# Will this change to a Trainium2 kernel pass its check?

The kernel runs 3 model parts in a row (mamba780, stable3, mt5d) on the 8 cores of one Trainium2 chip. It is written with Tile and Bass and kept as a source tree under src/, which a build step joins into one file. The check builds it, runs it in the instruction-level simulator with the race detector on, and compares the outputs with a reference. The source before the change passes.

## The change

~~~diff
--- a/src/schedule.py
+++ b/src/schedule.py
@@ -32,9 +32,8 @@
         m_load.weights(g, m, ins, at, at.pid)
         s_load.cache(g, s.k, ins["stable3_k_past"], range(1))
         s_vectors = g.stream.vectors("s_vectors", nc.sync, s_load.vectors(s, ins))
-        s_load.cache(g, s.k, ins["stable3_k_past"], range(1, 6))
-        s_load.cache(g, s.k, ins["stable3_k_past"], range(6, 12), (0, 384, 640))
-        s_load.projections(g, s, ins, range(5))
+        s_load.cache(g, s.k, ins["stable3_k_past"], range(1, 12))
+        s_load.projections(g, s, ins)
         switch(g, LOG_EXP)
         at.ready = consts.build(g)
         at.cleared = links.clear(g, m)
@@ -69,7 +68,7 @@
     x.gather(m.y0[:], m.y[:], "R p c -> S p R c")
     nc.gpsimd.dma_start(out=by_core(outs[0][:, :]), in_=m.y0[:])
     with g.section("turn b"):
-        turns.turn("ADADADADADADAD")
+        turns.turn("ADADADADADA")
 def stable(g, m, s, t, at, x, ins, outs, turns):
     nc = g.nc
     with g.section("attention"):
@@ -98,7 +97,8 @@
         scores.rows(g, s, at, 0, scored[0])
         scores.scores(g, s, at, 1)
         scored.append(at.scored)
-        scores.scores(g, s, at, 2)
+        turns.turn("AAA")
+        scores.scores(g, s, at, 2, turns.free)
         softmax.powers(g, s, at, 0)
         scores.rows(g, s, at, 1, scored[1])
         softmax.weights(g, s, at, 0)
--- a/src/stable3/load.py
+++ b/src/stable3/load.py
@@ -8,22 +8,17 @@
         for s in range(2):
             loads.append((p.turn, p.turn[:, i, c.ROT * s:c.ROT * (s + 1)], get(name)[0:1, :].to_broadcast([c.B, c.ROT])))
     return loads
-def projections(g, p, ins, groups):
-    tickets = {}
-    for i in groups:
-        tile, tickets[i] = p.w[i], []
+def projections(g, p, ins):
+    for i, tile in enumerate(p.w):
         for j, name in enumerate(("w_q", "w_k", "w_v")):
             rows = ins["stable3_" + name].rearrange("(p k) c -> p k c", k=c.KT)[:, c.GROUP * i:c.GROUP * (i + 1), :]
-            tickets[i].append(g.stream.load(tile, tile[:, j], rows, run=256))
-    return tickets
-def cache(g, tiles, source, loads=range(2 * c.PAIRS // c.IN_TILE), cuts=(0, c.ROW)):
+            g.stream.load(tile, tile[:, j], rows, run=256)
+def cache(g, tiles, source, loads=range(2 * c.PAIRS // c.IN_TILE)):
     tickets = []
     for first in (c.IN_LOAD * i for i in loads):
         tile, at = tiles[first // c.IN_TILE][:].rearrange("p (m x) -> p m x", x=c.ROW), first % c.IN_TILE
         rows = source[2 * first:2 * (first + c.IN_LOAD)].rearrange("(m q) h (hi lo) e -> (q h hi) m (lo e)", q=2, lo=c.LOW)
-        for a, b in zip(cuts, cuts[1:]):
-            ticket = g.stream.load(tiles[first // c.IN_TILE], tile[:, at:at + c.IN_LOAD, a:b], rows[:, :, a:b])
-        tickets.append(ticket)
+        tickets.append(g.stream.load(tiles[first // c.IN_TILE], tile[:, at:at + c.IN_LOAD, :], rows))
     return tickets
 def head_weights(g, p, ins, pid):
     rows = ins["stable3_w_o"].rearrange("(k p) c -> p k c", p=c.HEAD)
--- a/src/stable3/scores.py
+++ b/src/stable3/scores.py
@@ -1,8 +1,8 @@
 from src.stable3 import config as c
-def scores(g, p, at, n):
+def scores(g, p, at, n, turned=()):
     nc, pe, dve = g.nc, g.pe, g.dve
     banks = g.arena.pairs[n % 2]
-    for ready in at.qb.values():
+    for ready in [*at.qb.values(), *turned]:
         nc.tensor.wait_ge(*ready)
     if n == 1:
         nc.tensor.wait_ge(g.act.sem, at.k_raw)
~~~

## Review

The change moves turns between the sections, merges cache loads and adds a wait in scores. What order do the lines of src/schedule.py give to loads and turns?

~~~text
$ cat -n src/schedule.py | sed -n '1,80p'
1	from types import SimpleNamespace
2	from concourse import mybir
3	import concourse.bass as bass
4	from src.common import consts
5	from src.common.clock import warm
6	from src.common.tables import EXP_TANH, LOG_EXP, switch
7	from src.mamba780 import conv, decay, finish, gate, links, mix
8	from src.mamba780 import load as m_load
9	from src.mamba780 import norm as m_norm
10	from src.mt5d import add_out, cross_attention, forward, own_attention, prepare, source
11	from src.mt5d import load as t_load
12	from src.mt5d import norm as t_norm
13	from src.stable3 import config as sc
14	from src.stable3 import keys, masks, out, project, queries, scores, softmax, values
15	from src.stable3 import load as s_load
16	from src.stable3 import norm as s_norm
17	Engine = mybir.EngineType
18	ORDERED = {Engine.PE, Engine.Activation, Engine.DVE, Engine.Pool}
19	INT32 = mybir.dt.int32
20	def by_core(columns):
21	    return columns.rearrange("t (r c) -> t r c", r=8)
22	def mamba(g, m, s, t, at, x, ins, outs, turns):
23	    nc = g.nc
24	    with g.section("mamba in"):
25	        at.x = g.stream.vectors("m_x", nc.scalar, [(m.x, m.x[:], ins["mamba780_x"][:, :])])
26	        at.early = g.stream.vectors("m_early", nc.scalar, m_load.early(m, ins))
27	        at.rows = g.stream.vectors("rows", nc.scalar, g.vectors.loads)
28	        at.pid = nc.sync.partition_id()
29	        at.late = g.stream.vectors("m_late", nc.sync, m_load.late(m, ins, at.pid))
30	        at.w_pair = g.stream.vectors("m_pair", nc.sync, m_load.pair(m, ins))
31	        m_load.gate(g, m, ins, at)
32	        m_load.weights(g, m, ins, at, at.pid)
33	        s_load.cache(g, s.k, ins["stable3_k_past"], range(1))
34	        s_vectors = g.stream.vectors("s_vectors", nc.sync, s_load.vectors(s, ins))
35	        s_load.cache(g, s.k, ins["stable3_k_past"], range(1, 6))
36	        s_load.cache(g, s.k, ins["stable3_k_past"], range(6, 12), (0, 384, 640))
37	        s_load.projections(g, s, ins, range(5))
38	        switch(g, LOG_EXP)
39	        at.ready = consts.build(g)
40	        at.cleared = links.clear(g, m)
41	        queries.clear(g, s)
42	        masks.masks(g, s, at)
43	        s_norm.constants(g, s, s_vectors)
44	        conv.diagonals(g, m, at, range(3, 5), at.early, 7)
45	        m_norm.norm(g, m, at)
46	        decay.steps(g, m, at)
47	        warm(g, 5, 4)
48	        switch(g, EXP_TANH)
49	        conv.diagonals(g, m, at, range(0, 3), at.late, 6)
50	        at.pair = conv.conv(g, m, at, m.w_pair, at.w_pair, (3, 2), (4, 5))
51	        decay.fade(g, m, at)
52	        at.vectors = g.vectors.turn(g, at.rows, 7)
53	        gate.gate(g, m, at)
54	        links.links(g, m, at)
55	        conv.skips(g, m, at)
56	        at.val = conv.conv(g, m, at, m.w_val, at.w_val, (0, 3), (6, 7))
57	        warm(g, 5, 5)
58	        links.weighted(g, m, at)
59	        warm(g, 5, 3)
60	        mix.mix(g, m, at)
61	        warm(g, 5, 3)
62	        mix.parts(g, m, at)
63	        switch(g, LOG_EXP)
64	    x.deal(m.every[:].bitcast(INT32), m.mine[:].bitcast(INT32), "R p S c -> S p R c")
65	    with g.section("turn a"):
66	        turns.turn("ADADADADADADADAD")
67	    with g.section("mamba out"):
68	        finish.finish(g, m, at)
69	    x.gather(m.y0[:], m.y[:], "R p c -> S p R c")
70	    nc.gpsimd.dma_start(out=by_core(outs[0][:, :]), in_=m.y0[:])
71	    with g.section("turn b"):
72	        turns.turn("ADADADADADADAD")
73	def stable(g, m, s, t, at, x, ins, outs, turns):
74	    nc = g.nc
75	    with g.section("attention"):
76	        own = s_load.residual(g, s, m.y0, nc.gpsimd.partition_id())
77	        s_norm.stats(g, s, at, m.y0)
78	        warm(g, 2, 14, m.y0)
79	        s_norm.norm(g, s, at, m.y0)
80	        warm(g, 2, 6)
~~~

Lines 64 to 72 print turn a with 16 letters and turn b with 14 in the source before the change; cache loads and projections stand at lines 33 to 37. What follows the scores calls?

~~~text
$ cat -n src/schedule.py | sed -n '80,159p'
80	        warm(g, 2, 6)
81	        project.project(g, s, at)
82	        v_loads = s_load.cache(g, s.v, ins["stable3_v_past"], range(8))
83	        nc.sync.wait_ge(*own)
84	        nc.sync.wait_ge(g.pe.sem, at.h_read)
85	        v_loads += s_load.cache(g, s.v, ins["stable3_v_past"], range(8, 12))
86	        s_load.head_weights(g, s, ins, at.pid)
87	        for names, tiles in ((("w_q", "w_k", "w_v"), (t.wq, t.wk, t.wv)), (("w_ck", "w_cv", "w_cq"), (t.wck, t.wcv, t.wcq))):
88	            t_load.heads(g, ins, at.pid, names, tiles)
89	        s_load.rest_weights(g, s, ins, at.pid)
90	        values.clear(g, s, at)
91	        project.turn(g, s, at)
92	        project.product(g, s, at)
93	        queries.queries(g, s, at)
94	        scores.scores(g, s, at, 0)
95	        scored = [at.scored]
96	        project.spread(g, s, at)
97	        softmax.new_scores(g, s, at)
98	        scores.rows(g, s, at, 0, scored[0])
99	        scores.scores(g, s, at, 1)
100	        scored.append(at.scored)
101	        scores.scores(g, s, at, 2)
102	        softmax.powers(g, s, at, 0)
103	        scores.rows(g, s, at, 1, scored[1])
104	        softmax.weights(g, s, at, 0)
105	        softmax.powers(g, s, at, 1)
106	        scores.rows(g, s, at, 2, at.scored)
107	        softmax.weights(g, s, at, 1)
108	        softmax.powers(g, s, at, 2)
109	        softmax.weights(g, s, at, 2)
110	        nc.sync.wait_ge(g.pe.sem, at.scored)
111	        t_load.rows(g, ins, "mem", t.mem)
112	        values.values(g, s, at, v_loads, 0)
113	        values.values(g, s, at, v_loads, 1)
114	        values.new_weights(g, s, at)
115	        values.values(g, s, at, v_loads, 2)
116	        values.finish(g, s, at)
117	    x.gather(s.every[:, :32 * sc.B].rearrange("p (r h b) -> p r h b", r=8, h=sc.HEADS), s.mix[:], "R p h b -> S p R h b")
118	    src = source.Source(g, t)
119	    with g.section("source"):
120	        prepare.prepare(g, t)
121	        src.turn("ADADAD")
122	    with g.section("head out"):
123	        span = slice(0, sc.HEAD_OUT)
124	        out.add(g, s.y_head, s.x_head, 2, span, out.multiply(g, s, s.wo_head, 2, span))
125	    x.gather(t.x[:], s.y_head[:], "R p c -> S p R c")
126	    with g.section("source keys"):
127	        src.keys(0)
128	        src.keys(1)
129	    return src
130	def decoder(g, s, t, at, x, ins, outs, src):
131	    nc = g.nc
132	    every1, every2 = (e[:].rearrange("p (r t) -> p r t", r=8) for e in (t.every1, t.every2))
133	    with g.section("own attention"):
134	        t_norm.norm(g, t, at, t.x, 0)
135	        nc.sync.wait_ge(g.pe.sem, g.pe.n)
136	        t_load.out_weights(g, ins, "w_o", t.wo)
137	        own_attention.projections(g, t, at)
138	        own_attention.scores(g, t, at)
139	        src.values()
140	        own_attention.mix(g, t, at)
141	    x.gather(every1, t.mix[:], "R p t -> S p R t")
142	    with g.section("clock a"):
143	        warm(g, 7, 13)
144	    mid, tail = slice(0, sc.MID_OUT), slice(sc.MID_OUT, sc.REST_OUT)
145	    with g.section("cross attention"):
146	        halves = add_out.add_out(g, t, at, t.every1, t.wo, t.x, t.x1)
147	        nc.sync.wait_ge(g.pe.sem, at.added)
148	        t_load.out_weights(g, ins, "w_co", t.wco)
149	        for name, tile in (("w_gate", t.wg), ("w_up", t.wu), ("w_down", t.wd)):
150	            t_load.rows(g, ins, name, tile)
151	        t_norm.norm(g, t, at, t.x1, 1, halves)
152	        q = t_norm.project(g, t, at, t.wcq, 3)
153	        t_norm.spread(g, t, at)
154	        t_norm.queries(g, t, at, q, 3)
155	        cross_attention.scores(g, t, at)
156	        done = out.multiply(g, s, s.wo_rest, 2, mid)
157	        cross_attention.softmax(g, t, at)
158	        cross_attention.mix(g, t, at)
159	        out.add(g, s.y_rest, s.x_rest, 2, mid, done)
~~~

Lines 93 to 101 put scores 0, 1 and 2 in the attention section, with 16 and 14 turns before them, and the change adds a wait in src/stable3/scores.py. How does scores read its tiles and banks?

~~~text
$ cat -n src/stable3/scores.py | sed -n '1,45p'
1	from src.stable3 import config as c
2	def scores(g, p, at, n):
3	    nc, pe, dve = g.nc, g.pe, g.dve
4	    banks = g.arena.pairs[n % 2]
5	    for ready in at.qb.values():
6	        nc.tensor.wait_ge(*ready)
7	    if n == 1:
8	        nc.tensor.wait_ge(g.act.sem, at.k_raw)
9	    elif n == 2:
10	        nc.tensor.wait_ge(dve.sem, at.st[0])
11	    for i in range(c.IN_THIRD):
12	        pair = c.IN_THIRD * n + i
13	        tile, done = p.k[pair // c.IN_TILE], 0
14	        for j, (first, shifts) in enumerate(c.CUTS):
15	            count, chunk, col = len(shifts), 128 * (5 * (pair % c.IN_TILE) + j), 64 * i + 8 * first
16	            last = nc.tensor.matmul(banks[:, col:col + 8 * count], tile[:, chunk:chunk + 128], p.qb[:, done:done + count, :, 2 * pair:2 * pair + 2],
17	                                    start=(i % 8, j) == (0, 0), stop=(i % 8, j) == (7, 4), skip_group_check=True)
18	            done += count
19	    at.scored = pe.up(last)
20	    g.finished(p.qb, *p.k[2 * n:2 * n + 2], banks)
21	def rows(g, p, at, n, scored):
22	    nc, pe, dve = g.nc, g.pe, g.dve
23	    banks = g.arena.pairs[n % 2]
24	    nc.vector.wait_ge(pe.sem, scored)
25	    for quarter in range(4):
26	        quad = slice(32 * quarter, 32 * quarter + 32)
27	        src = banks[quad, :].rearrange("p (i s a l q) -> p q a s i l", s=c.LOW, a=2, l=2, q=2)[:, quarter // 2, quarter % 2]
28	        at.st[n] = dve.up(nc.vector.transpose(p.st[quad, n, :], src))
29	    g.finished(p.st, banks)
~~~

Line 14 of src/schedule.py imports keys, the likely home of the turns. What does a turn write, which banks does it take, and what does free hold?

~~~text
$ cat -n src/stable3/keys.py | sed -n '1,60p'
1	from src.common.arena import BF16
2	from src.common.clock import warm
3	from src.stable3 import config as c
4	class Keys:
5	    def __init__(self, g, p):
6	        self.g, self.p, self.count, self.free, self.open = g, p, 0, [None, None], None
7	    def turn(self, engines, warm_bank=None):
8	        g = self.g
9	        nc, pe, act, dve = g.nc, g.pe, g.act, g.dve
10	        if self.open is not g.open:
11	            self.open, self.free = g.open, [None, None]
12	        start = self.count // c.TURNS
13	        for letter in engines:
14	            tile, at = self.p.k[self.count // c.TURNS], self.count % c.TURNS
15	            flat = tile[:, 1024 * at:1024 * at + 1024]
16	            side = self.count % 2
17	            ps = g.arena.bank(6 + side, BF16)
18	            if self.free[side]:
19	                nc.tensor.wait_ge(*self.free[side])
20	            for i in range(8):
21	                last = nc.tensor.transpose(ps[:, 128 * i:128 * i + 128], flat[:, 128 * i:128 * i + 128], g.consts.ident[:])
22	            done = pe.up(last)
23	            if warm_bank is not None:
24	                warm(g, warm_bank, 2)
25	            count, engine, copy = (act, nc.scalar, nc.scalar.copy) if letter == "A" else (dve, nc.vector, nc.vector.tensor_copy)
26	            engine.wait_ge(pe.sem, done)
27	            self.free[side] = count.sem, count.up(copy(flat, ps))
28	            self.count += 1
29	        g.finished(g.consts.ident, g.arena.pairs[3], *self.p.k[start:-(-self.count // c.TURNS)])
~~~

src/stable3/keys.py lines 10 to 28 give bank 6 plus side, reset free on a new section, and so take bank 7 with no wait at the first moved turn if count is 27. The hazard on bank 7 needs the complete list of users of bank 6, bank 7 and pairs[3] in the attention section. Which lines under src/stable3 take a bank or pair?

~~~text
$ grep -rnE 'bank\(|pairs\[|banks?\b.*=|warm\(' src/stable3
src/stable3/norm.py:39:        ps = g.arena.bank(bank)
src/stable3/norm.py:50:    g.finished(y0, p.mean, p.h, p.rstd, p.gain, p.ht, k.ident, g.arena.pairs[0], g.arena.pairs[2], g.arena.pairs[3])
src/stable3/queries.py:13:        bank = (0, 1, 5)[i % 3]
src/stable3/queries.py:14:        ps = g.arena.bank(bank, BF16)[:, :2 * c.HEADS * c.B]
src/stable3/queries.py:24:        free[bank] = at.qb[letter] = count.sem, count.up(copy(p.qb[:, 2 * i:2 * i + 2].rearrange("p i h b -> p (i h b)"), ps))
src/stable3/queries.py:25:    g.finished(p.q, p.qb, k.ident, g.arena.pairs[0], g.arena.pairs[2])
src/stable3/values.py:17:    ps = g.arena.bank(6)[:c.B, :c.HEADS]
src/stable3/values.py:22:    g.finished(p.p_spread, p.by_pair, p.p_new, p.by_head, p.new_diag, k.ident32, g.arena.pairs[3])
src/stable3/values.py:25:    mix = g.arena.bank(5)[:, :c.HEADS * c.B].rearrange("p (h b) -> p b h", h=c.HEADS)
src/stable3/values.py:38:    g.finished(p.pb, *p.v[2 * n:2 * n + 2], g.arena.pairs[2])
src/stable3/values.py:41:    mix = g.arena.bank(5)[:c.HEAD, :c.HEADS * c.B].rearrange("p (h b) -> p h b", h=c.HEADS)
src/stable3/values.py:48:    g.finished(p.v_new, p.new_diag, p.mix, g.arena.pairs[2])
src/stable3/project.py:11:            last = nc.tensor.matmul(g.arena.bank(2 + i)[:c.B, :c.OWN], p.ht[:, kt, :], tile[:, i, kt % c.GROUP, :],
src/stable3/project.py:14:    g.finished(p.ht, *p.w, *g.arena.pairs[1:3])
src/stable3/project.py:18:    at.k_raw = act.up(nc.scalar.copy(p.k_raw[:].rearrange("p h e -> p (h e)"), g.arena.bank(3)[:c.B, :c.OWN]))
src/stable3/project.py:19:    act.up(nc.scalar.copy(p.v_new[:], g.arena.bank(4)[:c.B, :c.OWN]))
src/stable3/project.py:21:    at.turned = rotate(g, p, nc.vector, dve, g.arena.bank(2)[:c.B, :c.OWN].rearrange("p (h e) -> p h e", h=c.HEADS), p.q[:, :, c.PAD:c.PAD + c.HEAD], 0)
src/stable3/project.py:22:    g.finished(p.q, p.k_raw, p.v_new, p.turn, p.straight, p.swap, *g.arena.pairs[1:3])
src/stable3/scores.py:4:    banks = g.arena.pairs[n % 2]
src/stable3/scores.py:23:    banks = g.arena.pairs[n % 2]
src/stable3/scores.py:27:        src = banks[quad, :].rearrange("p (i s a l q) -> p q a s i l", s=c.LOW, a=2, l=2, q=2)[:, quarter // 2, quarter % 2]
src/stable3/softmax.py:7:    ps = g.arena.bank(6)[:, :c.THIRDS]
src/stable3/softmax.py:12:    g.finished(p.s_spread, p.third, p.new, p.by_side, p.mask, g.arena.pairs[3])
src/stable3/out.py:5:    ps = g.arena.bank(bank)[:, :cols.stop - cols.start]
src/stable3/out.py:9:    g.finished(p.every, weights, g.arena.pairs[bank // 2])
src/stable3/out.py:13:    g.dve.up(g.nc.vector.tensor_tensor(y[:, cols], g.arena.bank(bank)[:c.B, :cols.stop - cols.start], x[:, cols], Alu.add))
src/stable3/out.py:14:    g.finished(y, x, g.arena.pairs[bank // 2])
src/stable3/keys.py:7:    def turn(self, engines, warm_bank=None):
src/stable3/keys.py:17:            ps = g.arena.bank(6 + side, BF16)
src/stable3/keys.py:24:                warm(g, warm_bank, 2)
src/stable3/keys.py:29:        g.finished(g.consts.ident, g.arena.pairs[3], *self.p.k[start:-(-self.count // c.TURNS)])
~~~

The list shows src/stable3/softmax.py line 7 on bank 6, called at schedule line 97 before the moved turns, whose second letter likely takes bank 6 with no wait. Which engine writes and which reads that bank?

~~~text
$ cat -n src/stable3/softmax.py | sed -n '1,60p'
1	from concourse import mybir
2	from src.stable3 import config as c
3	Act, Alu, Axis = mybir.ActivationFunctionType, mybir.AluOpType, mybir.AxisListType
4	def new_scores(g, p, at):
5	    nc, pe, act, dve = g.nc, g.pe, g.act, g.dve
6	    at.mask = dve.up(nc.vector.tensor_scalar(p.mask[:], p.by_side[:].unsqueeze(1).unsqueeze(3).to_broadcast([128, c.LOW, 2, 16]), -c.HIDE, c.HIDE, Alu.mult, Alu.add))
7	    ps = g.arena.bank(6)[:, :c.THIRDS]
8	    nc.tensor.wait_ge(dve.sem, at.s_spread)
9	    done = pe.up(nc.tensor.matmul(ps, p.s_spread[:].rearrange("p q a i l -> p (q a i l)"), p.third[:], start=True, stop=True))
10	    nc.scalar.wait_ge(pe.sem, done)
11	    at.new = act.up(nc.scalar.copy(p.new[:], ps))
12	    g.finished(p.s_spread, p.third, p.new, p.by_side, p.mask, g.arena.pairs[3])
13	def powers(g, p, at, n):
14	    nc, act, dve = g.nc, g.act, g.dve
15	    one = slice(n, n + 1)
16	    nc.vector.wait_ge(dve.sem, max(at.st[n], at.mask))
17	    nc.vector.wait_ge(act.sem, at.new)
18	    top = dve.up(nc.vector.tensor_tensor_reduce(p.st[:, n, :], p.st[:, n, :], p.mask[:].rearrange("p s l i -> p (s l i)"), 1.0, p.new[:, one],
19	                                                Alu.add, Alu.max, p.top[:, one]))
20	    nc.vector.wait_ge(dve.sem, top)
21	    shift = dve.up(nc.vector.tensor_scalar(p.shift_by[:, one], p.top[:, one], -c.SCALE, None, Alu.mult))
22	    nc.scalar.wait_ge(dve.sem, shift)
23	    act.up(nc.scalar.activation(p.e[:, n, :], p.st[:, n, :], Act.Exp, bias=p.shift_by[:, one], scale=c.SCALE, accum_out=p.total[:, one]))
24	    at.powers[n] = act.up(nc.scalar.activation(p.p_new[:, one], p.new[:, one], Act.Exp, bias=p.shift_by[:, one], scale=c.SCALE))
25	    g.finished(p.top, p.st, p.mask, p.shift_by, p.e, p.total, p.p_new, p.new)
26	def weights(g, p, at, n):
27	    nc, act, dve, pool = g.nc, g.act, g.dve, g.pool
28	    one = slice(n, n + 1)
29	    nc.vector.wait_ge(act.sem, at.powers[n])
30	    total = dve.up(nc.vector.tensor_tensor(p.total[:, one], p.total[:, one], p.p_new[:, one], Alu.add))
31	    nc.vector.wait_ge(dve.sem, total)
32	    inverse = dve.up(nc.vector.reciprocal(p.inverse[:, one], p.total[:, one]))
33	    nc.vector.wait_ge(dve.sem, inverse)
34	    scaled = dve.up(nc.vector.tensor_scalar(p.p[:, n, :], p.e[:, n, :], p.inverse[:, one], None, Alu.mult))
35	    at.p_new = dve.up(nc.vector.tensor_tensor(p.p_new[:, one], p.p_new[:, one], p.inverse[:, one], Alu.mult))
36	    nc.vector.wait_ge(dve.sem, scaled)
37	    nc.vector.wait_ge(pool.sem, at.pb_zero)
38	    for quarter in range(4):
39	        quad = slice(32 * quarter, 32 * quarter + 32)
40	        at.pb[n] = dve.up(nc.vector.transpose(p.pb[quad, n, :, :, 2 * quarter:2 * quarter + 2], p.p[quad, n, :].rearrange("p (s x) -> p s x", s=c.LOW)))
41	    g.finished(p.e, p.total, p.p_new, p.inverse, p.p, p.pb)
~~~

The same list shows src/stable3/norm.py line 39 taking a bank by number and line 50 releasing pairs 0, 2 and 3. Which bank numbers, writers and readers does the norm have, and does a count close bank 7?

~~~text
$ cat -n src/stable3/norm.py | sed -n '1,60p'
1	from concourse import mybir
2	from src.common.arena import BF16
3	from src.stable3 import config as c
4	Act, Alu, Axis = mybir.ActivationFunctionType, mybir.AluOpType, mybir.AxisListType
5	def constants(g, p, ticket):
6	    nc, pool = g.nc, g.pool
7	    nc.gpsimd.wait_ge(*ticket)
8	    pool.up(nc.gpsimd.tensor_scalar(p.turn[:, 1, :c.ROT], p.turn[:, 1, :c.ROT], -1.0, None, Alu.mult))
9	    pool.up(nc.gpsimd.tensor_copy(p.gain[:], p.gb[:]))
10	    g.finished(p.turn, p.gain, p.gb)
11	def stats(g, p, at, y0):
12	    nc, k, act, dve, pool = g.nc, g.consts, g.act, g.dve, g.pool
13	    x = y0[:].rearrange("p r c -> p (r c)")
14	    sums = at.arrived = dve.up(nc.vector.tensor_reduce(p.sums[:], x.rearrange("p (i c) -> p i c", i=3), Axis.X, Alu.add))
15	    nc.vector.wait_ge(dve.sem, sums)
16	    mean = dve.up(nc.vector.scalar_tensor_tensor(p.sums[:], p.sums[:], 1.0, p.weights[:], Alu.mult, Alu.mult, accum_out=p.mean[:]))
17	    for i, span in enumerate((slice(0, c.REPEAT), slice(c.REPEAT, c.INNER))):
18	        squares = act.up(nc.scalar.activation(p.h[:, span], x[:, span], Act.Square, accum_out=p.sq[:, i:i + 1]))
19	    nc.vector.wait_ge(dve.sem, mean)
20	    square = dve.up(nc.vector.tensor_tensor(p.mean2[:], p.mean[:], p.mean[:], Alu.mult))
21	    nc.vector.wait_ge(act.sem, squares)
22	    var = dve.up(nc.vector.scalar_tensor_tensor(p.var[:], p.sq[:, 0:1], 2.0, p.sq[:, 1:2], Alu.mult, Alu.add))
23	    nc.vector.wait_ge(dve.sem, var)
24	    var = dve.up(nc.vector.scalar_tensor_tensor(p.var[:], p.var[:], 1.0 / c.D, p.mean2[:], Alu.mult, Alu.subtract))
25	    nc.scalar.wait_ge(dve.sem, var)
26	    log = act.up(nc.scalar.activation(p.log[:], p.var[:], Act.Ln, bias=k.eps6[:]))
27	    nc.scalar.wait_ge(act.sem, log)
28	    at.rstd = act.up(nc.scalar.activation(p.rstd[:], p.log[:], Act.Exp, scale=-0.5))
29	    g.finished(y0, p.sums, p.weights, p.mean, p.h, p.sq, p.var, p.mean2, p.log, p.rstd, k.eps6)
30	PARTS = ((0, "D", range(0, 5)), (1, "A", range(5, 10)), (5, "D", range(10, 15)), (7, "A", range(15, 18)), (6, "D", range(18, c.KT)))
31	def norm(g, p, at, y0):
32	    nc, k, pe, act, dve = g.nc, g.consts, g.pe, g.act, g.dve
33	    x = y0[:].rearrange("p r c -> p (r c)")
34	    nc.vector.wait_ge(act.sem, at.rstd)
35	    for out, cols in ((slice(0, c.INNER), slice(0, c.INNER)), (slice(c.INNER, c.D), slice(0, c.REPEAT))):
36	        at.h = dve.up(nc.vector.tensor_scalar(p.h[:, out], x[:, cols], p.mean[:], p.rstd[:], Alu.add, Alu.mult))
37	    nc.tensor.wait_ge(dve.sem, at.h)
38	    for bank, letter, tiles in PARTS:
39	        ps = g.arena.bank(bank)
40	        for i, kt in enumerate(tiles):
41	            turned = nc.tensor.matmul(ps[:, c.B * i:c.B * i + c.B], p.h[:, kt::c.KT], k.ident[:, 32:], start=True, stop=True)
42	        at.h_read = pe.up(turned)
43	        (nc.scalar if letter == "A" else nc.vector).wait_ge(pe.sem, at.h_read)
44	        for i, kt in enumerate(tiles):
45	            src, gain, bias = ps[:, c.B * i:c.B * i + c.B], p.gain[:, 0, kt:kt + 1], p.gain[:, 1, kt:kt + 1]
46	            if letter == "A":
47	                at.ht_act = act.up(nc.scalar.activation(p.ht[:, kt, :], src, Act.Identity, scale=gain, bias=bias))
48	            else:
49	                at.ht_dve = dve.up(nc.vector.tensor_scalar(p.ht[:, kt, :], src, gain, bias, Alu.mult, Alu.add))
50	    g.finished(y0, p.mean, p.h, p.rstd, p.gain, p.ht, k.ident, g.arena.pairs[0], g.arena.pairs[2], g.arena.pairs[3])
~~~

The list put further bank uses at src/stable3/project.py lines 11 to 22. Which engine waits and counts stand there ahead of the moved turns?

~~~text
$ cat -n src/stable3/project.py | sed -n '1,60p'
1	from concourse import mybir
2	from src.stable3 import config as c
3	Act, Alu, Axis = mybir.ActivationFunctionType, mybir.AluOpType, mybir.AxisListType
4	def project(g, p, at):
5	    nc, pe, act, dve = g.nc, g.pe, g.act, g.dve
6	    nc.tensor.wait_ge(dve.sem, at.ht_dve)
7	    nc.tensor.wait_ge(act.sem, at.ht_act)
8	    for kt in range(c.KT):
9	        tile = p.w[kt // c.GROUP]
10	        for i in range(3):
11	            last = nc.tensor.matmul(g.arena.bank(2 + i)[:c.B, :c.OWN], p.ht[:, kt, :], tile[:, i, kt % c.GROUP, :],
12	                                    start=kt == 0, stop=kt == c.KT - 1)
13	    at.qkv = pe.up(last)
14	    g.finished(p.ht, *p.w, *g.arena.pairs[1:3])
15	def turn(g, p, at):
16	    nc, pe, act, dve = g.nc, g.pe, g.act, g.dve
17	    nc.scalar.wait_ge(pe.sem, at.qkv)
18	    at.k_raw = act.up(nc.scalar.copy(p.k_raw[:].rearrange("p h e -> p (h e)"), g.arena.bank(3)[:c.B, :c.OWN]))
19	    act.up(nc.scalar.copy(p.v_new[:], g.arena.bank(4)[:c.B, :c.OWN]))
20	    nc.vector.wait_ge(pe.sem, at.qkv)
21	    at.turned = rotate(g, p, nc.vector, dve, g.arena.bank(2)[:c.B, :c.OWN].rearrange("p (h e) -> p h e", h=c.HEADS), p.q[:, :, c.PAD:c.PAD + c.HEAD], 0)
22	    g.finished(p.q, p.k_raw, p.v_new, p.turn, p.straight, p.swap, *g.arena.pairs[1:3])
23	def rotate(g, p, engine, count, source, out, i):
24	    shape = [c.B, c.HEADS, 2 * c.ROT]
25	    count.up(engine.tensor_tensor(p.straight[:, i], source[:, :, :2 * c.ROT], p.turn[:, 0, :].unsqueeze(1).to_broadcast(shape), Alu.mult))
26	    for s in range(2):
27	        sin = p.turn[:, 1, c.ROT * s:c.ROT * (s + 1)].unsqueeze(1).to_broadcast([c.B, c.HEADS, c.ROT])
28	        crossed = count.up(engine.tensor_tensor(p.swap[:, i, :, s, :], source[:, :, c.ROT * (1 - s):c.ROT * (2 - s)], sin, Alu.mult))
29	    count.up(engine.tensor_copy(out[:, :, 2 * c.ROT:], source[:, :, 2 * c.ROT:]))
30	    engine.wait_ge(count.sem, crossed)
31	    return count.up(engine.tensor_tensor(out[:, :, :2 * c.ROT], p.straight[:, i], p.swap[:, i].rearrange("p h s r -> p h (s r)"), Alu.add))
32	def product(g, p, at):
33	    nc, act, dve, pool = g.nc, g.act, g.dve, g.pool
34	    nc.gpsimd.wait_ge(act.sem, at.k_raw)
35	    turned = rotate(g, p, nc.gpsimd, pool, p.k_raw[:], p.k_new[:], 1)
36	    nc.gpsimd.wait_ge(pool.sem, turned)
37	    nc.gpsimd.wait_ge(dve.sem, at.turned)
38	    at.product = pool.up(nc.gpsimd.tensor_tensor(p.product[:], p.q[:, :, c.PAD:c.PAD + c.HEAD], p.k_new[:], Alu.mult))
39	    g.finished(p.q, p.k_raw, p.k_new, p.turn, p.straight, p.swap, p.product)
40	def spread(g, p, at):
41	    nc, dve = g.nc, g.dve
42	    nc.vector.wait_ge(g.pool.sem, at.product)
43	    summed = dve.up(nc.vector.tensor_reduce(p.s_new[:], p.product[:], Axis.X, Alu.add))
44	    nc.vector.wait_ge(dve.sem, summed)
45	    shape = [c.B, 2, 16, 2]
46	    new = p.s_new[:].rearrange("p (a l) -> p a l", a=2).unsqueeze(2).to_broadcast(shape)
47	    for q in range(2):
48	        at.s_spread = dve.up(nc.vector.tensor_tensor(p.s_spread[:, q], p.by_seq[:, q].unsqueeze(1).unsqueeze(3).to_broadcast(shape), new, Alu.mult))
49	    g.finished(p.product, p.s_new, p.s_spread, p.by_seq)
~~~

Softmax line 11 has Activation copying bank 6, while scores 1 waits on counts set earlier and keys lines 10 to 19 drop the wait for the moved turn on bank 6; norm's bank 7 read is ordered by project line 7. Do the qb counts in src/stable3/queries.py precede new_scores?

~~~text
$ cat -n src/stable3/queries.py | sed -n '1,40p'
1	from src.common.arena import BF16
2	from src.stable3 import config as c
3	ENGINES = "DADDAD"
4	def clear(g, p):
5	    g.pool.up(g.nc.gpsimd.memset(p.q[:], 0.0))
6	    g.finished(p.q)
7	def queries(g, p, at):
8	    nc, k, pe, act, dve = g.nc, g.consts, g.pe, g.act, g.dve
9	    shifts = [d for _, cut in c.CUTS for d in cut]
10	    free = {}
11	    nc.tensor.wait_ge(dve.sem, at.turned)
12	    for i, letter in enumerate(ENGINES):
13	        bank = (0, 1, 5)[i % 3]
14	        ps = g.arena.bank(bank, BF16)[:, :2 * c.HEADS * c.B]
15	        if bank in free:
16	            nc.tensor.wait_ge(*free[bank])
17	        for j, d in enumerate(shifts[2 * i:2 * i + 2]):
18	            for h in range(c.HEADS):
19	                first = c.B * (c.HEADS * j + h)
20	                last = nc.tensor.transpose(ps[:, first:first + c.B], p.q[:, h, c.PAD + d:c.PAD + d + 128], k.ident[:c.B, :c.B])
21	        done = pe.up(last)
22	        count, engine, copy = (act, nc.scalar, nc.scalar.copy) if letter == "A" else (dve, nc.vector, nc.vector.tensor_copy)
23	        engine.wait_ge(pe.sem, done)
24	        free[bank] = at.qb[letter] = count.sem, count.up(copy(p.qb[:, 2 * i:2 * i + 2].rearrange("p i h b -> p (i h b)"), ps))
25	    g.finished(p.q, p.qb, k.ident, g.arena.pairs[0], g.arena.pairs[2])
~~~

The queries counts precede new_scores, so bank 6 is the place in doubt; keys.py line 1 imports from src/common/arena.py. Do bank(6) as float and as BF16 lie on the same PSUM bytes, and what are the pairs?

~~~text
$ cat -n src/common/arena.py | sed -n '1,50p'
1	from concourse import mybir
2	from src.common import memory
3	BF16, F32 = mybir.dt.bfloat16, mybir.dt.float32
4	BYTES = {BF16: 2, F32: 4}
5	class Region:
6	    def __init__(self, arena, start, end):
7	        self.arena, self.start, self.end, self.at = arena, start, end, start
8	    def again(self, skip=0):
9	        return Region(self.arena, self.start + skip, self.end)
10	    def take(self, name, shape, dtype, owner=None):
11	        count = BYTES[dtype]
12	        for n in shape[1:]:
13	            count *= n
14	        at = (self.at + 31) // 32 * 32
15	        assert at + count <= self.end, f"{name}: {at + count - self.end} bytes too many"
16	        self.at = at + count
17	        tensor = self.arena.nc.alloc_sbuf_tensor_at(name, list(shape), dtype, offset=self.arena.base + at)
18	        if owner is not None:
19	            owner.append(tensor)
20	        return tensor
21	class Arena:
22	    def __init__(self, nc, stack):
23	        self.nc = nc
24	        slab = stack.enter_context(nc.sbuf_tensor("arena", [128, memory.SIZE], mybir.dt.uint8))
25	        self.base = nc.lookup_mloc(slab).addr
26	        for name, (start, end) in memory.SPANS.items():
27	            setattr(self, name, Region(self, start, end))
28	        self.pairs = [nc.alloc_psum_tensor(f"pair{i}", [128, 1024], F32) for i in range(4)]
29	    def bank(self, i, dtype=F32):
30	        span = self.pairs[i // 2][:, 512 * (i % 2):512 * (i % 2) + 512]
31	        return span if dtype is F32 else span.bitcast(dtype)
~~~

The count of moved turns rests on one object kept through both functions. What does the end of src/schedule.py set?

~~~text
$ cat -n src/schedule.py | sed -n '160,215p'
160	    x.gather(every2, t.cmix[:], "R p t -> S p R t")
161	    with g.section("cross out"):
162	        done = out.multiply(g, s, s.wo_rest, 7, tail)
163	        halves = add_out.add_out(g, t, at, t.every2, t.wco, t.x1, t.x2)
164	        out.add(g, s.y_rest, s.x_rest, 7, tail, done)
165	    x.gather(t.rests[:], s.y_rest[:], "R p c -> S p R c")
166	    with g.section("forward"):
167	        g.stream.vectors("t_own", nc.sync, [(t.x2_own, t.x2_own[:], t.x2[:, bass.ds(at.pid * 96, 96)])], t.x2)
168	        t_norm.norm(g, t, at, t.x2, 2)
169	        switch(g, EXP_TANH)
170	        forward.hidden(g, t, at)
171	        t_norm.spread(g, t, at)
172	        forward.activate(g, t, at)
173	        forward.parts(g, t, at)
174	    x.deal(t.every3[:], t.parts[:], "R p S c -> S p R c")
175	    nc.sync.dma_start(out=by_core(outs[1][:, :768]), in_=t.x[:])
176	    nc.sync.dma_start(out=by_core(outs[1][:, 768:1536]), in_=t.rests[:, :, :sc.MID_OUT])
177	    nc.sync.dma_start(out=by_core(outs[1][:, 1536:]), in_=t.rests[:, :, sc.MID_OUT:])
178	    with g.section("last"):
179	        forward.finish(g, t)
180	    x.gather(t.last[:], t.y[:], "R p c -> S p R c")
181	    nc.sync.dma_start(out=by_core(outs[2][:, :]), in_=t.last[:])
182	def run(g, m, s, t, x, ins, outs):
183	    at = SimpleNamespace(pb={}, st={}, diag={}, powers={}, qb={})
184	    m.g_o = g.vectors.add(ins["mamba780_g_o"])
185	    t.gains = [g.vectors.add(ins["mt5d_" + name]) for name in ("g_a", "g_c", "g_m")]
186	    turns = keys.Keys(g, s)
187	    mamba(g, m, s, t, at, x, ins, outs, turns)
188	    src = stable(g, m, s, t, at, x, ins, outs, turns)
189	    decoder(g, s, t, at, x, ins, outs, src)
~~~

Keys is built at src/schedule.py line 186, and schedule line 110 holds the sync loads until scores 2, which follows the moved turns. The one hazard the lines leave unguarded is bank 6: does the check on the changed kernel report it?

## Verdict

1. The change merges cache loads and moves three of the 30 key turns (16 + 11 before, 3 moved) into attention, between scores 1 and scores 2.
2. The moved turns have counts 27, 28 and 29, so sides 1, 0, 1 and banks 7, 6, 7. keys.py lines 10 and 11 reset free in a new section, so the first two have no wait.
3. Bank 7: norm.py line 30 lets Activation read it; project.py line 7 makes the tensor engine wait for ht_act, the last such copy. Bank 7 is closed.
4. Bank 6: norm's DVE read is closed by ht_dve (project.py line 6). softmax.py lines 7 to 11 then write bank 6 by matmul, and Activation copies it to p.new. Afterwards the tensor engine waits for qb and k_raw (scores.py lines 5 to 8), both counted before that copy. Turn 28 then transposes into bank 6, overlapping the float columns. Nothing orders the Activation read with this write. Before, all turns ran in earlier sections.
5. Turn copies reach scores 2 through turns.free, both sides; closed. Line 110 keeps the mem loads behind scores 2; closed.
6. Engine order: Activation needs turn transposes that wait only on earlier work, DVE rows 0 precedes; no cycle was found.
7. Loads: the old projection tickets were unused.
8. The bank 6 race weighs most and likely fires.

Forecast: data race.

## The check

~~~text
tile_stack_mamba780_stable3_mt5d.py: 43 modules, 1545 lines
E   concourse.bass_interp.WorkerRaceCondition: Worker process crashed during simulation: 1 (exit code 1), 2 (exit code 1), 3 (exit code 1), 4 (exit code 1), 5 (exit code 1), 6 (exit code 1), 7 (exit code 1), 8 (exit code 1)
E   Worker 1 raised bass_rust.PsumBankConflict: PSUM bank conflict (core 0): PE WRITE(pair3) and the earlier Activation READ(pair3) both use PSUM bank 6, partitions 0-31, and nothing orders them: the earlier instruction is Activation instruction #70 and engine PE is only synchronized with Activation instructions through #69. Two engines may not access one 2048-byte PSUM bank within the same 32-partition quadrant at the same time, reads included and whether or not their bytes overlap (here partitions 0-127 on Activation and 0-127 on PE): the bank is one single-ported RAM per partition and the hardware does not arbitrate. On trn2 the NEFF runs to completion and NRT reports TRAINIUM_NC_ERROR_TYPE_PSUM_COLLISION (NRT_EXEC_COMPLETED_WITH_ERR, code 1004), a colliding read can return corrupted data and a colliding Activation or DVE write is mostly dropped; measured for every pairing of a PE write, an Activation read or write and a DVE read or write in one block, clean across quadrants and across banks. Order the two with a semaphore wait, or put them on different banks. (neuron-cc's schedul
E   Prior Instruction I-1527 : ACT TensorCopy wait:S[pe]>=71 out=[dt.float32@timed_kernel/s_new_195_set:[[3, 128], [1, 3]]] in=[dt.float32@pair3_set:[[1024, 128], [1, 3]]]  update:S[act]++1 layer=timed_kernel
E   Current Instruction I-1626 :  PE Matmult out=[dt.bfloat16@pair3_set:[[2048, 128], [1, 128]]] in=[dt.bfloat16@timed_kernel/ident_94_set:[[128, 128], [1, 128]], dt.bfloat16@timed_kernel/s_k5_160_set+3072:[[5120, 128], [1, 128]]] start_tensor_calc=True stop_tensor_calc=True is_transpose=True tile_size=(128, 128) tile_position=(0, 0)  layer=timed_kernel
E   Prior READ AP: PhysicalAccessPattern(ap=[[1024, 128], [1, 3]], offset=0, dtype=dt.float32, dynamic_ap_info=None, memref='pair3', memsetref='pair3_set', shape_register=None, bass_ap=None)
E   Current WRITE AP: PhysicalAccessPattern(ap=[[2048, 128], [1, 128]], offset=0, dtype=dt.bfloat16, dynamic_ap_info=None, memref='pair3', memsetref='pair3_set', shape_register=None, bass_ap=None)
E   Prior Instruction Traceback:
E     File "test_sim_stack_mamba780_stable3_mt5d.py", line 1161, in test_tile_stack_mamba780_stable3_mt5d
E       _rtest()
E     File "test_sim_stack_mamba780_stable3_mt5d.py", line 867, in test_tile_stack_mamba780_stable3_mt5d
E       _ret = tile_stack_mamba780_stable3_mt5d_kernel(tc, ins, outs)
E     File "src/main.py:33, in tile_stack_mamba780_stable3_mt5d_kernel
E       schedule__run(g, m, s, t, common_exchange__Exchange(cc), ins, outs)
E     File "src/schedule.py:188, in schedule__run
E       src = schedule__stable(g, m, s, t, at, x, ins, outs, turns)
E     File "src/schedule.py:96, in schedule__stable
E       stable3_softmax__new_scores(g, s, at)
E     File "src/stable3/softmax.py:11, in stable3_softmax__new_scores
E       at.new = act.up(nc.scalar.copy(p.new[:], ps))
E   Current Instruction Traceback:
E     File "test_sim_stack_mamba780_stable3_mt5d.py", line 1161, in test_tile_stack_mamba780_stable3_mt5d
E       _rtest()
E     File "test_sim_stack_mamba780_stable3_mt5d.py", line 867, in test_tile_stack_mamba780_stable3_mt5d
E       _ret = tile_stack_mamba780_stable3_mt5d_kernel(tc, ins, outs)
E     File "src/main.py:33, in tile_stack_mamba780_stable3_mt5d_kernel
E       schedule__run(g, m, s, t, common_exchange__Exchange(cc), ins, outs)
E     File "src/schedule.py:188, in schedule__run
E       src = schedule__stable(g, m, s, t, at, x, ins, outs, turns)
E     File "src/schedule.py:100, in schedule__stable
E       turns.turn("AAA")
E     File "src/stable3/keys.py:21, in turn
E       last = nc.tensor.transpose(ps[:, 128 * i:128 * i + 128], flat[:, 128 * i:128 * i + 128], g.consts.ident[:])
E   (The other workers' errors are in this exception's `raised`, and on stderr.)
1 failed
~~~

## Finding the cause

The check answered yes: it reports bank 6, the Activation TensorCopy of softmax.py line 11 against the tensor engine's transpose of keys.py line 21 called from schedule.py line 100. Does one tensor-engine wait on at.new ahead of the moved turns let the kernel pass?

The message names PSUM bank 6 in pair3: Activation instruction 70, the copy to p.new at src/stable3/softmax.py line 11, reads it, and a transpose at src/stable3/keys.py line 21 writes it, while the tensor engine knows Activation only through instruction 69. Added line 100 of src/schedule.py runs turns 27, 28 and 29 in the attention section. keys.py line 11 clears free for a new section, so turn 28, on side 0 and hence bank 6, waits for nothing. The tensor engine's waits in scores 1 are on the qb counts and k_raw, which precede the copy that sets at.new. Before the change the turns ended in turn b, in a section before new_scores used the bank.

~~~diff
--- a/src/schedule.py
+++ b/src/schedule.py
@@ -97,6 +97,7 @@
         scores.rows(g, s, at, 0, scored[0])
         scores.scores(g, s, at, 1)
         scored.append(at.scored)
+        nc.tensor.wait_ge(g.act.sem, at.new)
         turns.turn("AAA")
         scores.scores(g, s, at, 2, turns.free)
         softmax.powers(g, s, at, 0)
~~~

The kernel likely passes. The tensor engine then waits for the copy of bank 6 before it transposes there, at.new is counted in the same section, and the copy needs only the earlier matmul of new_scores, so no cycle of waits should arise. Outputs should match the reference.

~~~text
tile_stack_mamba780_stable3_mt5d.py: 43 modules, 1546 lines
Relative error of output 0 in the simulator: 3.768e-03
Relative error of output 1 in the simulator: 4.823e-03
Relative error of output 2 in the simulator: 7.775e-03
1 passed
~~~

## Why

The change calls turns.turn("AAA") in the attention section of src/schedule.py, after softmax.new_scores. Keys.turn in src/stable3/keys.py resets free when the section changes, so the second moved turn, count 28 on side 0, transposes into PSUM bank 6 (pair3) without a wait on free. Activation's copy of bank 6 to p.new, softmax.py line 11, was not ordered before that write: the tensor engine's waits in scores 1, on at.qb and at.k_raw, name counts set before that copy. The failing run reported PsumBankConflict between these two instructions. The patch added one line, a tensor-engine wait on at.new before the turns, and that run passed.

In these runs, transposing into bank 6 after new_scores failed without a wait on its copy and held with one, while the original source held with its turns in sections before new_scores.

Read before the verdict: src/schedule.py:1-80, src/schedule.py:80-159, src/stable3/scores.py:1-45, src/stable3/keys.py:1-60, src/stable3/softmax.py:1-60, src/stable3/norm.py:1-60, src/stable3/project.py:1-60, src/stable3/queries.py:1-40, src/common/arena.py:1-50, src/schedule.py:160-215.
